# Will this change to a Trainium2 kernel pass its check?

The kernel runs 3 model parts in a row (amd135, samvit, qwen05) on the 8 cores of one Trainium2 chip. It is written with Tile and Bass and kept as a source tree under src/, which a build step joins into one file. The check builds it, runs it in the instruction-level simulator with the race detector on, and compares the outputs with a reference. The source before the change passes.

## The change

~~~diff
--- a/src/amd135/attention.py
+++ b/src/amd135/attention.py
@@ -6,7 +6,7 @@
 from src.common.matmul import accumulate
 from src.common.order import copy_on
 from src.common.routes import PAIR
-BY_ACT = (1, 2, 4, 7, 10)
+BY_ACT = (1, 2, 4, 5, 7, 10)
 BLOCKS = (3, 2, 1, 0)
 SLOTS = (2, 1, 0)
 UNITS = [(j, slot) for j in BLOCKS for slot in SLOTS]
--- a/src/samvit/ffn.py
+++ b/src/samvit/ffn.py
@@ -11,7 +11,7 @@
         self.hT, self.hidT = [a["s.n2.hT"], a["s.other.hT"]], [a[f"s.hid{i}T"] for i in range(2)]
         self.pre, self.hid = ([a[f"s.{n}{i}"] for i in range(2)] for n in ("pre", "hid"))
         self.there, self.back = a["s.there"], a["s.back"]
-        self.ps, self.halves = {}, [0, 0]
+        self.ps, self.sums, self.out = {}, {}, 0
     def do(self, pieces):
         for p in pieces.split():
             getattr(self, p[0])(int(p[1:]))
@@ -46,15 +46,18 @@
         ps, hidT = env.arena.banks("s.ps_down", 7 - i // 2, [P, hi - lo], F32), self.hidT[who]
         w = [env.stream.get(f"s.w_down{g}") for g in range(GROUPS)]
         accumulate(env, ps[:], [(hidT[:, c, :], w[c // BLOCKS][:, c % BLOCKS, lo:hi]) for c in range(hidT.shape[1])])
-        self.halves[who] += 1
-        if who == OTHER:
-            env.dve.tensor_copy(out=self.there[:, lo:hi], in_=ps[:])
-            if self.halves[who] == 2:
-                ffn.share(self.talk, "y", self.there[:], self.back[:])
+        self.sums[i] = ps
+        if len(self.sums) == 4:
+            env.stream.free(*(f"s.w_down{g}" for g in range(GROUPS)))
+    def C(self, i):
+        cols = slice(*column_groups(D)[i % 2])
+        if i < 2:
+            self.env.dve.tensor_copy(out=self.there[:, cols], in_=self.sums[i][:])
+            self.out += 1
         else:
-            env.residual.add(ps[:], slice(lo, hi))
-        if sum(self.halves) == 4:
-            env.stream.free(*(f"s.w_down{g}" for g in range(GROUPS)))
+            self.env.residual.add(self.sums[i][:], cols)
+        if i < 2 and self.out == 2:
+            ffn.share(self.talk, "y", self.there[:], self.back[:])
     def end(self, y, cols):
         env = self.env
         env.dve.tensor_tensor(out=y[:, cols], in0=self.back[:, cols], in1=env.arena["x"][:, cols], op=ALU.add)
--- a/src/schedule.py
+++ b/src/schedule.py
@@ -32,7 +32,7 @@
 from src.samvit.ffn import Ffn
 STAGES = ["setup", *amd_plan.STAGES, *sam_plan.STAGES, *qwen_plan.STAGES]
 LIMIT = 206 * 1024
-FILL = dict(norm="P5", products="A4 F3 A5 F4 D1", turned="F5", scores="D0")
+FILL = dict(norm="A4 P5", products="A5 F3", turn="F4", turned="F5", scores="D1", part1="C1", gather="D0 C0")
 BY_HAND = {ENG.PE, ENG.Activation, ENG.DVE, ENG.SP, ENG.Pool}
 def prepare(env, sbuf, psum):
     bufs = [Buf("x", (P, D), F32, "setup", "q.merge"), *consts.buffers(STAGES[-1]), *root.buffers("setup", STAGES[-1])]
@@ -127,7 +127,7 @@
         env.stream.hold(a["q.all"][:, 0, :].bitcast(BF16))
         handover.store(env, a["a.y"][:], a["a.yall"], env.outs[0])
         for i, (lo, hi) in enumerate(column_groups(SAM_D)):
-            ffn.do(f"D{2 + i}")
+            ffn.do(f"D{2 + i} C{2 + i}")
             ffn.end(a["s.y"], slice(lo, hi))
             handover.rows_to_root(talk, f"y1.{i}", a["s.y"][:, lo:hi], a[f"s.yall{i}"])
         qwen_ffn.run(env)
~~~

## Review

The diff splits the down projection D of src/samvit/ffn.py into a matmul part D and a copy part C, and moves FILL hooks in src/schedule.py. This look reads src/samvit/ffn.py in full: which banks and tiles do A, P, F and D use?

~~~text
$ cat -n src/samvit/ffn.py | sed -n '1,75p'
1	from src.common import ffn, norm
2	from src.common.env import ACT, ALU, BF16, F32, P
3	from src.common.ffn import OTHER, OWN
4	from src.common.matmul import HALF, accumulate, column_groups
5	from src.samvit.config import D, EPS, GROUPS
6	ORDER = ((OWN, 0), (OWN, 1), (OTHER, 0), (OTHER, 1), (OTHER, 2), (OWN, 2))
7	BLOCKS = HALF // P
8	class Ffn:
9	    def __init__(self, env, talk):
10	        self.env, self.talk, a = env, talk, env.arena
11	        self.hT, self.hidT = [a["s.n2.hT"], a["s.other.hT"]], [a[f"s.hid{i}T"] for i in range(2)]
12	        self.pre, self.hid = ([a[f"s.{n}{i}"] for i in range(2)] for n in ("pre", "hid"))
13	        self.there, self.back = a["s.there"], a["s.back"]
14	        self.ps, self.halves = {}, [0, 0]
15	    def do(self, pieces):
16	        for p in pieces.split():
17	            getattr(self, p[0])(int(p[1:]))
18	    def norm(self):
19	        env, col = self.env, lambda n: lambda c: self.env.columns["s"].col(n, c)
20	        norm.ln_features(env, "s.n2", env.arena["x"], col("g_m"), col("b_m"), EPS, (4, 5))
21	    def share(self):
22	        env, x = self.env, self.env.arena["x"]
23	        ffn.share(self.talk, "hT", self.hT[OWN][:], self.hT[OTHER][:])
24	        env.pool.tensor_tensor(out=x[:], in0=x[:], in1=env.arena["s.b_down"][:], op=ALU.add)
25	    def P(self, k):
26	        who, g = ORDER[k]
27	        w, ps = self.env.stream.get(f"s.w_up{g}"), self.env.arena.banks("s.psU", 6 + k % 2, [P, HALF], F32)
28	        accumulate(self.env, ps[:], [(self.hT[who][:, c, :], w[:, c, :]) for c in range(w.shape[1])])
29	        self.ps[k] = ps
30	        if k == len(ORDER) - 1:
31	            self.env.stream.free(*(f"s.w_up{i}" for i in range(GROUPS)))
32	    def A(self, k):
33	        g, pre = ORDER[k][1], self.pre[k % 2]
34	        bias = self.env.arena["s.b_up"][:, g * HALF : (g + 1) * HALF]
35	        self.env.dve.tensor_tensor(out=pre[:], in0=self.ps[k][:], in1=bias, op=ALU.add)
36	        self.env.act.activation(self.hid[k % 2][:], pre[:], ACT.Gelu_apprx_tanh)
37	    def F(self, k):
38	        who, g = ORDER[k]
39	        ps = self.env.arena.banks("s.psH", 5, [P, BLOCKS, P], BF16)
40	        for b in range(BLOCKS):
41	            self.env.pe.transpose(ps[:, b, :], self.hid[k % 2][:, b * P : (b + 1) * P], self.env.consts.ident[:])
42	        self.env.act.copy(self.hidT[who][:, g * BLOCKS : (g + 1) * BLOCKS, :], ps[:])
43	    def D(self, i):
44	        env, who = self.env, (OTHER, OWN)[i // 2]
45	        lo, hi = column_groups(D)[i % 2]
46	        ps, hidT = env.arena.banks("s.ps_down", 7 - i // 2, [P, hi - lo], F32), self.hidT[who]
47	        w = [env.stream.get(f"s.w_down{g}") for g in range(GROUPS)]
48	        accumulate(env, ps[:], [(hidT[:, c, :], w[c // BLOCKS][:, c % BLOCKS, lo:hi]) for c in range(hidT.shape[1])])
49	        self.halves[who] += 1
50	        if who == OTHER:
51	            env.dve.tensor_copy(out=self.there[:, lo:hi], in_=ps[:])
52	            if self.halves[who] == 2:
53	                ffn.share(self.talk, "y", self.there[:], self.back[:])
54	        else:
55	            env.residual.add(ps[:], slice(lo, hi))
56	        if sum(self.halves) == 4:
57	            env.stream.free(*(f"s.w_down{g}" for g in range(GROUPS)))
58	    def end(self, y, cols):
59	        env = self.env
60	        env.dve.tensor_tensor(out=y[:, cols], in0=self.back[:, cols], in1=env.arena["x"][:, cols], op=ALU.add)
~~~

It showed A(k) writes hid[k % 2] and F(k) reads hid[k % 2], so FILL products "A5 F3" names A5 ahead of F3 on one index, 1; P uses bank 6 + k % 2, F bank 5, D banks 7 and 6. From the third file of the diff: where does src/schedule.py set FILL and build the Ffn object?

~~~text
$ cat -n src/schedule.py | sed -n '30,109p'
30	from src.samvit.config import D as SAM_D
31	from src.samvit.early import Early
32	from src.samvit.ffn import Ffn
33	STAGES = ["setup", *amd_plan.STAGES, *sam_plan.STAGES, *qwen_plan.STAGES]
34	LIMIT = 206 * 1024
35	FILL = dict(norm="P5", products="A4 F3 A5 F4 D1", turned="F5", scores="D0")
36	BY_HAND = {ENG.PE, ENG.Activation, ENG.DVE, ENG.SP, ENG.Pool}
37	def prepare(env, sbuf, psum):
38	    bufs = [Buf("x", (P, D), F32, "setup", "q.merge"), *consts.buffers(STAGES[-1]), *root.buffers("setup", STAGES[-1])]
39	    bufs += [*amd_plan.buffers(), *sam_plan.buffers(), *qwen_plan.buffers()]
40	    env.arena = a = Arena(sbuf, psum, bufs, STAGES, LIMIT)
41	    env.stream = Stream(env, a.top, LIMIT - a.top)
42	    env.exchange = Exchange(env)
43	    env.flow = Flow(env, "flow")
44	def run(env):
45	    a = env.arena
46	    env.consts = consts.Consts(env)
47	    for i in range(2):
48	        env.sp.dma_start(out=a[f"a0.x{i}"][:], in_=env.ins["amd135_x"][i * P : (i + 1) * P, :])
49	    amd_setup.inputs(env)
50	    amd, sam, qwen = windows.plan(env)
51	    env.stream.open(amd[0]["first"][:1])
52	    amd_setup.later_inputs(env)
53	    env.stream.open(amd[0]["first"][1:])
54	    env.consts.parity(env)
55	    amd_qkv.warm(env, 10)
56	    env.columns["a"].turn(5)
57	    env.rank_on_sp = env.sp.partition_id()
58	    amd_setup.own_rows(env)
59	    sam_setup.own_columns(env)
60	    env.residual = Residual(env, a["x"])
61	    env.residual.restart(a["a0.xb"][:])
62	    amd_layer(env, 0, amd[0], a["a1.xb"], first_extras)
63	    amd_layer(env, 1, amd[1], a["a.y"], second_extras)
64	    sam_and_qwen(env, sam, qwen)
65	def first_extras(env, stage):
66	    if stage == "sends":
67	        sam_setup.flips(env)
68	        amd_setup.masks(env)
69	    elif stage == "arrivals":
70	        sam_setup.position_bias(env)
71	        amd_setup.tables(env, "own")
72	        env.residual.settle()
73	    elif stage == "attention":
74	        sam_setup.inputs(env)
75	    elif stage == "hidden":
76	        sam_setup.repeat_rows(env)
77	def second_extras(env, stage):
78	    if stage == "arrivals":
79	        env.columns["s"].turn(5)
80	        env.columns["e"].turn(5)
81	    elif stage == "attention":
82	        qwen_setup.inputs(env)
83	def amd_layer(env, l, window, out, extras):
84	    partner = ("n1T", "nst1") if l else ()
85	    targets = [env.arena[f"a{l}.{n}"] for n in (*partner, "v", "qT", "kT", "mixed", "h1T", "fst1", "back")]
86	    with env.exchange.open(targets, (*(("n", "nst") if l else ()), "k", "v", "q", "mix", "hT", "st", "y")) as talk:
87	        values = amd_qkv.run(env, l, talk, lambda: extras(env, "sends"))
88	        extras(env, "arrivals")
89	        env.stream.hold(values[:, 0, :])
90	        env.stream.open(window["attention"])
91	        extras(env, "attention")
92	        amd_attention.run(env, l, talk)
93	        amd_merge.run(env, l, window["merge"])
94	        amd_ffn.run(env, l, talk, out, window["hidden"], lambda: extras(env, "hidden"))
95	def sam_and_qwen(env, sam, qwen):
96	    a = env.arena
97	    names = ("s.kT1", "s.v1", "s.other.hT", "s.back", "a.yall", "s.yall0", "s.yall1", "e.rows", "e.res", "e.parts", "q.all", "q.parts")
98	    sends = ("k", "v", "hT", "y", "y0", "rows", "res", "eparts", "y1.0", "y1.1", "all", "parts")
99	    with env.exchange.open([a[n] for n in names], sends) as talk:
100	        sam_qkv.run(env, talk, a["a.y"], sam["start"], lambda: qwen_setup.turn_cache(env))
101	        env.stream.hold(a["s.v1"][:, :P])
102	        env.stream.open(sam["attention"])
103	        sam_merge.add_bias(env)
104	        sam_attention.run(env)
105	        handover.rows_to_root(talk, "y0", a["a.y"][:], a["a.yall"])
106	        sam_merge.run(env, sam["merge"])
107	        ffn, early = Ffn(env, talk), Early(env, talk)
108	        early.pick_residual()
109	        ffn.norm()
~~~

It showed FILL at line 35 and the Ffn object built at line 107, but the lines stop at 109, so how the fills run is not shown yet. From the hunk at 127: in which order do the lines from 107 on call ffn.do, early and the FILL entries, and where do F0, F1 and A3 stand?

~~~text
$ cat -n src/schedule.py | sed -n '105,150p'
105	        handover.rows_to_root(talk, "y0", a["a.y"][:], a["a.yall"])
106	        sam_merge.run(env, sam["merge"])
107	        ffn, early = Ffn(env, talk), Early(env, talk)
108	        early.pick_residual()
109	        ffn.norm()
110	        early.give_rows(a["s.n2.hT"][:])
111	        ffn.share()
112	        early.give_residual()
113	        env.stream.open(sam["early"], thin=True)
114	        ffn.do("P0 A0 P1")
115	        early.up()
116	        ffn.do("F0 A1")
117	        early.down()
118	        ffn.do("P2 F1 A2 P3 F2 A3 P4")
119	        talk.arrive_at_root([handover.rows_at_root(a["a.yall"], "y0")])
120	        early.arrive(qwen_inputs.residual(env))
121	        fill = lambda slot: ffn.do(FILL.get(slot, ""))
122	        first = qwen_qkv.run(env, fill)
123	        env.stream.open(qwen["input"], first)
124	        env.stream.open(qwen["later"])
125	        qwen_attention.run(env, fill)
126	        qwen_merge.run(env, talk, fill)
127	        env.stream.hold(a["q.all"][:, 0, :].bitcast(BF16))
128	        handover.store(env, a["a.y"][:], a["a.yall"], env.outs[0])
129	        for i, (lo, hi) in enumerate(column_groups(SAM_D)):
130	            ffn.do(f"D{2 + i}")
131	            ffn.end(a["s.y"], slice(lo, hi))
132	            handover.rows_to_root(talk, f"y1.{i}", a["s.y"][:, lo:hi], a[f"s.yall{i}"])
133	        qwen_ffn.run(env)
134	        qwen_output.send(env, talk)
135	        talk.arrive_at_root([handover.rows_at_root(a[f"s.yall{i}"], f"y1.{i}") for i in range(2)])
136	        for i, (lo, hi) in enumerate(column_groups(SAM_D)):
137	            handover.store(env, a["s.y"][:, lo:hi], a[f"s.yall{i}"], env.outs[1][:, lo:hi])
138	        qwen_output.run(env, talk)
~~~

FILL passes stage names such as norm, products, turned and scores, and the diff adds turn, part1 and gather. This look searches src for the code that calls those names: which file runs each hook, and in which order?

~~~text
$ grep -rnE 'FILL|fill\(|filler|\"(norm|products|turn|turned|scores|part1|gather)\"' src
src/qwen05/merge.py:15:    normed(env, "g_m", row[:, :HALF_ROW].bitcast(BF16).rearrange("p (c b) -> p c b", b=MINE), lambda: fill("norm2"))
src/qwen05/merge.py:18:    fill("gather")
src/qwen05/plan.py:15:        b("turn", (P, P), BF16, LOADED, "q.qkv"),
src/qwen05/attention.py:23:        fill(f"part{n}")
src/qwen05/attention.py:42:            fill("turned")
src/qwen05/attention.py:45:    fill("scores")
src/qwen05/qkv.py:8:    first = normed(env, "g_a", hT[:], lambda: fill("norm"))
src/qwen05/qkv.py:18:    fill("products")
src/qwen05/qkv.py:31:    fill("turn")
src/samvit/attention.py:9:TURNS = {"score": 2, "lower": 3, "rise": 2, "turn": 2, "leave": 2}
src/samvit/attention.py:62:            self.go("turn", p)
src/schedule.py:35:FILL = dict(norm="P5", products="A4 F3 A5 F4 D1", turned="F5", scores="D0")
src/schedule.py:121:        fill = lambda slot: ffn.do(FILL.get(slot, ""))
src/common/chain.py:2:    ENGINE = {"score": "pe", "lower": "dve", "rise": "act", "turn": "pe", "mix": "pe"}
src/common/chain.py:3:    READS = {"lower": "score", "rise": "lower", "turn": "rise", "leave": "turn", "mix": "leave"}
src/common/chain.py:4:    FREED = {"score": "lower", "lower": "rise", "rise": "turn", "turn": "leave", "leave": "mix"}
src/amd135/attention.py:13:TURNS = {"score": 2, "lower": 3, "rise": 2, "turn": 2, "leave": 2}
src/amd135/attention.py:83:            self.go("turn", u)
src/amd135/qkv.py:25:        getattr(t, {"k": "product", "q": "product", "v": "product", "T": "turn", "V": "values", "G": "give"}[step[0]])(step[0], int(step[1]))
~~~

Lines 118 to 125 of src/schedule.py run "P2 F1 A2 P3 F2 A3 P4", then norm and products, so A5 now stands between A3 and F3 on hid[1]. Hazards named: overwritten hid1, a PSUM bank held between D and C, late stream frees, engine load of BY_ACT. Which lines declare hid, and which take banks?

~~~text
$ grep -rnE 'hid\{?|s\.hid|banks\(|BY_ACT' src
src/windows.py:14:            hidden=some(first, "down0 down1") + some(second, "k q v"),
src/windows.py:19:            hidden=some(second, "down0 down1") + some(s, "k v"),
src/qwen05/output.py:18:    ps = a.banks("q.psY", 0, [SEQS, CHUNKS, P], BF16)
src/qwen05/inputs.py:10:    ps = a.banks("q.psN", 1, [P, CHUNKS, MINE], F32)
src/qwen05/setup.py:47:            ps = a.banks("q.psK", 4 + (2 * b + h) % 2, [P, half, P], BF16)
src/qwen05/merge.py:10:    ps = a.banks("q.psO", 0, [P, CHUNKS, MINE], F32)
src/qwen05/plan.py:39:        b("hidT", (P, FC, SEQS), BF16, "q.ffn"),
src/qwen05/attention.py:16:            turned = env.arena.banks("q.psP", 6, [P, BLOCKS // 2, MINE * KV, 32], BF16)
src/qwen05/attention.py:31:    new = a.banks("q.Sn", 4, [P, 1], F32)
src/qwen05/attention.py:38:        s.append(a.banks("q.S", n, [P, PART], F32))
src/qwen05/attention.py:57:    ps = a.banks("q.psPn", 5, [MINE, P], BF16)
src/qwen05/attention.py:67:    o = a.banks("q.O", 5, [P, MINE, G], F32)
src/qwen05/attention.py:80:    ps = a.banks("q.psI", 4, [P, MINE * G], F32)
src/qwen05/ffn.py:6:    hidT, part = a["q.hidT"], a["q.part"]
src/qwen05/ffn.py:11:        ps[n] = a.banks(f"q.ps_{n}", 2 + i, [P, FC, SEQS], F32)
src/qwen05/ffn.py:19:        env.dve.tensor_tensor(out=hidT[at], in0=ps["up"][at], in1=a["q.silu"][at], op=ALU.mult)
src/qwen05/ffn.py:21:    out = a.banks("q.ps_down", 4, [P, CHUNKS, SEQS], F32)
src/qwen05/ffn.py:24:        pairs = [(whole[:, fc, cols], hidT[:, fc, :]) for fc in range(FC - 1)]
src/qwen05/ffn.py:25:        pairs.append((rest[:, 0, cols], hidT[: rows_of(FC - 1), FC - 1, :]))
src/qwen05/qkv.py:10:    ps = a.banks("q.psQ", 2, [P, G + 1, MINE], F32)
src/qwen05/qkv.py:16:    psv = a.banks("q.psV", 3, [MINE, P], F32)
src/qwen05/qkv.py:29:    ps = a.banks("q.psR", 0, [P, G + 1, MINE], F32)
src/samvit/setup.py:41:            ps = a.banks("s.psB", k, [P, 4, P], F32)
src/samvit/merge.py:16:    out = project_banks(env, "s.ps_o", 0, mixT, [env.stream.get("s.w_o")])
src/samvit/early.py:11:        names = ("h", "rows", "xs", "res", "pre", "hid", "part", "parts")
src/samvit/early.py:12:        self.h, self.rows, self.xs, self.res, self.pre, self.hid, self.part, self.parts = (a["e." + n] for n in names)
src/samvit/early.py:19:        self.psX = env.arena.banks("e.psX", 1, [P, CHUNKS, SEQS], F32)
src/samvit/early.py:34:        ps = env.arena.banks("e.psE", 0, [P, BLOCKS, SEQS], F32)
src/samvit/early.py:44:        env.act.activation(self.hid[:], self.pre[:], ACT.Gelu_apprx_tanh)
src/samvit/early.py:48:        ps = env.arena.banks("e.psD", 0, [P, CHUNKS, SEQS], F32)
src/samvit/early.py:53:                    last = env.pe.matmul(ps[:, m, :], w[g][:, b, m * P : (m + 1) * P], self.hid[:, i, :], start=i == 0, stop=i == BLOCKS - 1)
src/samvit/early.py:55:        self._by_rank("early_down", products, [ps, self.hid, *w])
src/samvit/plan.py:37:        *(b(f"hid{i}T", (P, FH // P, P), BF16, ffn, DOWN) for i in range(2)),
src/samvit/plan.py:39:        *(b(f"hid{i}", (P, 512), BF16, ffn, HIDDEN) for i in range(2)),
src/samvit/plan.py:51:        b("hid", (P, 3, 16), BF16),
src/samvit/attention.py:18:        self.s = [[a.banks("s.S", 2 * k + i, [P, 2, P], F32) for i in range(2)] for k in range(2)]
src/samvit/attention.py:19:        self.psP = [a.banks("s.psP", 4 + k, [P, 4, P], BF16) for k in range(2)]
src/samvit/attention.py:20:        self.o = a.banks("s.O", 6, [P, HEADS, E], F32)
src/samvit/ffn.py:11:        self.hT, self.hidT = [a["s.n2.hT"], a["s.other.hT"]], [a[f"s.hid{i}T"] for i in range(2)]
src/samvit/ffn.py:12:        self.pre, self.hid = ([a[f"s.{n}{i}"] for i in range(2)] for n in ("pre", "hid"))
(100 lines in all)
~~~

It showed hid0 and hid1 declared as two arena buffers at src/samvit/plan.py line 39, and q.psP in bank 6, q.psPn and q.O in bank 5. From fill("turned"), fill("scores") and fill(f"part{n}") in src/qwen05/attention.py: in which order do D1, C1 and F5 run there, and which banks stand live between D1 and C1?

~~~text
$ cat -n src/qwen05/attention.py | sed -n '9,88p'
9	    s, new = _scores(env, fill)
10	    least, sums, inv = st[:, 26:27], st[:, 30:35], st[:, 36:37]
11	    env.dve.tensor_scalar(out=least, in0=st[:, 25:26], scalar1=-SCALE, scalar2=None, op0=ALU.mult)
12	    for n in range(PARTS):
13	        cols = slice(n * PART, (n + 1) * PART)
14	        env.act.activation(env.arena["q.probs"][:, cols], s[n][:], ACT.Exp, scale=SCALE, bias=least, accum_out=sums[:, n : n + 1])
15	        if n % 2 == 0:
16	            turned = env.arena.banks("q.psP", 6, [P, BLOCKS // 2, MINE * KV, 32], BF16)
17	        _turn(env, n, turned)
18	        if n == 0:
19	            env.act.activation(sums[:, 4:5], new[:], ACT.Exp, scale=SCALE, bias=least)
20	            _new_token(env, sums[:, 4:5])
21	        if n % 2:
22	            _leave(env, n // 2, turned)
23	        fill(f"part{n}")
24	    env.dve.reduce_sum(out=st[:, 35:36], in_=sums, axis=axis.X)
25	    env.dve.reciprocal(out=inv, in_=st[:, 35:36])
26	    env.dve.tensor_scalar(out=env.arena["q.invE"][:], in0=env.arena["q.places"][:], scalar1=inv, scalar2=None, op0=ALU.mult)
27	    _mix(env)
28	def _scores(env, fill):
29	    a, st, axis = env.arena, env.arena["q.st"], env.axis
30	    qT, kT, kn = a["q.qT"], a["q.kT"], a["q.kn"]
31	    new = a.banks("q.Sn", 4, [P, 1], F32)
32	    for b, k in COMBOS:
33	        env.pe.matmul(new[group(b, k), :], qT[half(k), b, :], kn[half(k), b : b + 1], start=True, stop=True)
34	    top, s = st[:, 20:25], []
35	    env.dve.tensor_copy(out=top[:, 4:5], in_=new[:])
36	    for n in range(PARTS):
37	        cols = slice(n * PART, (n + 1) * PART)
38	        s.append(a.banks("q.S", n, [P, PART], F32))
39	        for b, k in COMBOS:
40	            env.pe.matmul(s[n][group(b, k), :], qT[half(k), b, :], kT[half(k), b, cols], start=True, stop=True)
41	        if n == 0:
42	            fill("turned")
43	        env.dve.reduce_max(out=top[:, n : n + 1], in_=s[n][:], axis=axis.X)
44	    ready(env, ACT.Exp)
45	    fill("scores")
46	    env.dve.reduce_max(out=st[:, 25:26], in_=top, axis=axis.X)
47	    return s, new
48	def _turn(env, n, turned):
49	    per = PART // P
50	    for i in range(per):
51	        block = n * per + i
52	        out = turned[:, block % (BLOCKS // 2)].rearrange("p c g -> p (c g)")
53	        env.pe.transpose(out, env.arena["q.probs"][:, block * P : (block + 1) * P], env.consts.ident[:])
54	def _new_token(env, p):
55	    a = env.arena
56	    env.dve.tensor_scalar(out=a["q.pn"][:], in0=a["q.mine"][:], scalar1=p, scalar2=None, op0=ALU.mult)
57	    ps = a.banks("q.psPn", 5, [MINE, P], BF16)
58	    env.pe.transpose(ps[:], a["q.pn"][:], env.consts.ident[:])
59	    env.dve.tensor_copy(out=a["q.pnT"][:], in_=ps[:])
60	def _leave(env, h, turned):
61	    blocks = slice(h * BLOCKS // 2, (h + 1) * BLOCKS // 2)
62	    env.dve.tensor_copy(out=env.arena["q.pT"][:, blocks], in_=turned[:, :, :, :G])
63	def _mix(env):
64	    a, v = env.arena, env.stream.get("q.v")
65	    pT, vn = a["q.pT"], a["q.vn"]
66	    rows = a["q.pnT"][:].rearrange("t (b k g) -> t k b g", b=MINE, k=KV)
67	    o = a.banks("q.O", 5, [P, MINE, G], F32)
68	    for k in range(KV):
69	        env.pe.matmul(o[half(k)], vn[:, half(k)], rows[:, k, :, :G], start=True, stop=False, skip_group_check=True)
70	    for n in range(BLOCKS):
71	        for b, k in COMBOS:
72	            last = n == BLOCKS - 1
73	            env.pe.matmul(o[half(k), b, :], v[:, b, k, n * E : (n + 1) * E], pT[:, n, KV * b + k, :], start=False, stop=last, skip_group_check=True)
74	        if n == BLOCKS // 2:
75	            _spread(env)
76	    inv = a["q.invF"][:].rearrange("p (b g) -> p b g", b=MINE)
77	    env.dve.tensor_tensor(out=a["q.mixT"][:], in0=o[:], in1=inv, op=ALU.mult)
78	def _spread(env):
79	    a = env.arena
80	    ps = a.banks("q.psI", 4, [P, MINE * G], F32)
81	    env.pe.matmul(ps[:], a["q.heads"][:], a["q.invE"][:], start=True, stop=True)
82	    env.dve.tensor_copy(out=a["q.invF"][:], in_=ps[:])
~~~

The search for hid and banks gives src/samvit/plan.py lines 37 and 39 as the places of hid0T, hid1T, hid0 and hid1. How long, in stage names, do the hid, pre, there and back buffers live?

~~~text
$ cat -n src/samvit/plan.py | sed -n '1,60p'
1	from src.common import columns
2	from src.common.arena import Buf
3	from src.common.env import BF16, CORES, F32, P
4	from src.common.matmul import column_groups
5	from src.samvit.config import CHUNKS, D, FH, HEADS
6	STAGES = ["s.qkv", "s.attn", "s.merge", "s.ffn"]
7	LOADED, TURNED = "a0.attn", "a1.qkv"
8	HIDDEN, DOWN = "q.attn", "q.merge"
9	def buffers():
10	    b = lambda n, shape, dtype, first, last=None: Buf("s." + n, shape, dtype, first, last or first)
11	    qkv, attn, merge, ffn = STAGES
12	    return [
13	        *columns.buffers("s", LOADED, TURNED, ffn),
14	        *columns.buffers("eb", "a0.qkv", TURNED, ffn),
15	        *_early(),
16	        b("b_rows", (1, 5 * D + FH), BF16, LOADED, "a0.ffn"),
17	        *(b(f"b_{n}", (P, D), BF16, "a0.ffn", last) for n, last in (("q", qkv), ("k", qkv), ("v", qkv), ("o", merge), ("down", ffn))),
18	        b("b_up", (P, FH), BF16, "a0.ffn", HIDDEN),
19	        b("table", (32, HEADS, 480), BF16, "setup", "a0.qkv"),
20	        b("flips", (32, 4, 32), BF16, "a0.qkv"),
21	        b("bias", (P, HEADS, 2, P), BF16, "a0.qkv", attn),
22	        b("y", (P, D), BF16, DOWN, "q.out"),
23	        *(b(f"yall{i}", (P, CORES - 1, hi - lo), BF16, qkv, "q.out") for i, (lo, hi) in enumerate(column_groups(D))),
24	        b("mixed", (P, D), BF16, attn, merge),
25	        b("mixT", (P, CHUNKS, P), BF16, merge),
26	        b("ast", (P, 64), F32, attn),
27	        b("qT", (P, CHUNKS, P), BF16, qkv, attn),
28	        *(b(f"{n}.sb", (P, D), BF16, qkv) for n in "qk"),
29	        *(b(f"kT{i}", (P, CHUNKS, P), BF16, qkv, ("q.out", attn)[i]) for i in range(2)),
30	        *(b(f"v{i}", (P, D), BF16, qkv, ("q.out", attn)[i]) for i in range(2)),
31	        *(b(f"low{i}", (P, 2, 256), F32, attn) for i in range(3)),
32	        b("seen", (P, 1), BF16, attn),
33	        *(b(f"probs{i}", (P, 2, 256), BF16, attn) for i in range(2)),
34	        *(b(f"pT{i}", (P, 4, P), BF16, attn) for i in range(2)),
35	        *(x for n, s in (("n1", qkv), ("n2", ffn)) for x in (b(n + ".xn", (P, D), BF16, s), b(n + ".hT", (P, CHUNKS, P), BF16, s, "q.out" if n == "n2" else s), b(n + ".stats", (P, 16), F32, s))),
36	        b("other.hT", (P, CHUNKS, P), BF16, qkv, HIDDEN),
37	        *(b(f"hid{i}T", (P, FH // P, P), BF16, ffn, DOWN) for i in range(2)),
38	        *(b(f"pre{i}", (P, 512), F32, ffn, HIDDEN) for i in range(2)),
39	        *(b(f"hid{i}", (P, 512), BF16, ffn, HIDDEN) for i in range(2)),
40	        b("there", (P, D), F32, HIDDEN, "q.out"),
41	        b("back", (P, D), F32, qkv, DOWN),
42	    ]
43	def _early():
44	    b = lambda n, shape, dtype, first="s.ffn", last="q.in": Buf("e." + n, shape, dtype, first, last)
45	    return [
46	        b("h", (P, CHUNKS, 16), BF16, last="q.out"),
47	        b("rows", (P, CHUNKS, 16), BF16, "s.qkv"),
48	        b("xs", (P, CORES, CHUNKS, 2), F32, last="q.out"),
49	        b("res", (P, CHUNKS, 2), F32, "s.qkv"),
50	        b("pre", (P, 3, 16), F32),
51	        b("hid", (P, 3, 16), BF16),
52	        b("part", (P, CORES, CHUNKS, 2), F32, last="q.out"),
53	        b("parts", (P, CORES, CHUNKS, 2), F32, "s.qkv"),
54	        b("y", (P, CHUNKS, 2), BF16, "q.in"),
55	    ]
~~~

The grep placed fill("norm") at line 8, fill("products") at line 18 and fill("turn") at line 31 of src/qwen05/qkv.py. This look reads the file: do those three run in that order, so that A4, A5, F3 and F4 keep the order that FILL gives?

~~~text
$ cat -n src/qwen05/qkv.py | sed -n '1,50p'
1	from src.common.env import ALU, F32, P
2	from src.common.matmul import accumulate
3	from src.qwen05.config import CHUNKS, E, G, KV, MINE, half
4	from src.qwen05.inputs import normed
5	def run(env, fill):
6	    a = env.arena
7	    hT, qk = a["q.hT"], a["q.qk"]
8	    first = normed(env, "g_a", hT[:], lambda: fill("norm"))
9	    wq, wk, wv = (env.stream.get(f"q.w_{n}") for n in "qkv")
10	    ps = a.banks("q.psQ", 2, [P, G + 1, MINE], F32)
11	    for g in range(G):
12	        for k in range(KV):
13	            cols = slice(E * (G * k + g), E * (G * k + g + 1))
14	            accumulate(env, ps[half(k), g, :], [(wq[:, c, cols], hT[:, c, :]) for c in range(CHUNKS)])
15	    accumulate(env, ps[:, G, :], [(wk[:, c, :], hT[:, c, :]) for c in range(CHUNKS)])
16	    psv = a.banks("q.psV", 3, [MINE, P], F32)
17	    accumulate(env, psv[:], [(hT[:, c, :], wv[:, c, :]) for c in range(CHUNKS)])
18	    fill("products")
19	    env.stream.free("q.w_q", "q.w_k", "q.w_v")
20	    bias = env.columns["q"].some("b_qk", G + 1)
21	    env.dve.tensor_tensor(out=qk[:], in0=ps[:], in1=bias.unsqueeze(2).broadcast_to([P, G + 1, MINE]), op=ALU.add)
22	    env.dve.tensor_tensor(out=a["q.vn"][:], in0=psv[:], in1=a["q.b_v"][:], op=ALU.add)
23	    _turn(env, fill)
24	    return first
25	def _turn(env, fill):
26	    a = env.arena
27	    qk, qkb, t = a["q.qk"], a["q.qkb"], a["q.qkt"]
28	    env.act.copy(qkb[:], qk[:])
29	    ps = a.banks("q.psR", 0, [P, G + 1, MINE], F32)
30	    env.pe.matmul(ps[:].rearrange("p g b -> p (g b)"), a["q.turn"][:], qkb[:].rearrange("p g b -> p (g b)"), start=True, stop=True)
31	    fill("turn")
32	    cos, sin = env.columns["q"].col("cos", 0), env.columns["q"].col("sin", 0)
33	    env.dve.tensor_scalar(out=t[:], in0=ps[:], scalar1=sin, scalar2=None, op0=ALU.mult)
34	    out = a["q.qT"][:, :, :G].rearrange("p b g -> p g b")
35	    env.dve.scalar_tensor_tensor(out=out, in0=qk[:, :G, :], scalar=cos, in1=t[:, :G, :], op0=ALU.mult, op1=ALU.add)
36	    env.dve.scalar_tensor_tensor(out=a["q.kn"][:], in0=qk[:, G, :], scalar=cos, in1=t[:, G, :], op0=ALU.mult, op1=ALU.add)
~~~

It showed norm, products, turn in that code order; the look at src/qwen05/attention.py showed turned, scores, part1 and banks 0 to 6, and plan.py has hid0 and hid1 live to q.attn. So D1 holds bank 7 to C1. The first hunk alters BY_ACT. From that name: which copies does unit 5 move in src/amd135/attention.py?

~~~text
$ cat -n src/amd135/attention.py | sed -n '1,80p'
1	from src.amd135.config import E, KEYS, MINE, SCALE, heads, key_blocks, query, rows
2	from src.common import softmax
3	from src.common.activate import ready
4	from src.common.chain import Chain
5	from src.common.env import ACT, BF16, CORES, F32, P
6	from src.common.matmul import accumulate
7	from src.common.order import copy_on
8	from src.common.routes import PAIR
9	BY_ACT = (1, 2, 4, 7, 10)
10	BLOCKS = (3, 2, 1, 0)
11	SLOTS = (2, 1, 0)
12	UNITS = [(j, slot) for j in BLOCKS for slot in SLOTS]
13	TURNS = {"score": 2, "lower": 3, "rise": 2, "turn": 2, "leave": 2}
14	class Causal(Chain):
15	    def __init__(self, env, l):
16	        super().__init__(env, len(UNITS), TURNS)
17	        a, pre = env.arena, f"a{l}."
18	        self.kT, self.v, self.qT, self.st = (a[pre + n] for n in ("kT", "v", "qT", "ast"))
19	        some = lambda n, count: [a[f"{pre}{n}{i}"] for i in range(count)]
20	        self.low, self.probs, self.pT, self.out = some("low", 3), some("probs", 2), some("pT", 2), some("mix", 4)
21	        self.s = [a.banks(pre + "S", 2 * k, [P, KEYS], F32) for k in range(2)]
22	        self.psP = [a.banks(pre + "psP", 4 + k, [P, 8, P], BF16) for k in range(2)]
23	        self.o = [a.banks(pre + "O", 6 + k, [P, MINE, E], F32) for k in range(2)]
24	        self.mask, self.finished = a["a.mask"], {}
25	    def keys(self, u):
26	        return key_blocks(*UNITS[u]) * P
27	    def col(self, u, k):
28	        j, i = UNITS[u]
29	        c = 16 * j + 4 * k + i
30	        return self.st[:, c : c + 1]
31	    def leaver(self, u):
32	        return "act" if u in BY_ACT else "dve"
33	    def _products(self, u):
34	        j, slot = UNITS[u]
35	        part, n, out = rows(slot), key_blocks(j, slot), []
36	        for b in range(0, n, 4):
37	            e = min(b + 4, n)
38	            args = (self.s[u % 2][:, b * P : e * P], self.qT[part, query(j, slot), :], self.kT[part, b:e, :])
39	            out.append(lambda args=args: self.env.pe.matmul(*args, start=True, stop=True))
40	        return out
41	    def score(self, u):
42	        return [m() for m in self._products(u)][-1]
43	    def score_pair(self, u):
44	        self.flow.wait("pe", *(self.marks["lower"][w - 2] for w in (u, u + 1) if w >= 2))
45	        steps = [m for pair in zip(self._products(u), self._products(u + 1)) for m in pair]
46	        last = [m() for m in steps][-1]
47	        self.marks["score"][u] = self.marks["score"][u + 1] = ("pe", self.flow.mark("pe", last))
48	    def lower(self, u):
49	        n = self.keys(u)
50	        mask = self.mask[:, int(UNITS[u][1] == 1), KEYS - n :]
51	        return softmax.masked_low(self.env, self.s[u % 2][:, :n], mask, self.low[u % 3][:, :n], self.col(u, 0), SCALE)
52	    def rise(self, u):
53	        n = self.keys(u)
54	        return softmax.exponentials(self.env, self.low[u % 3][:, :n], self.col(u, 0), self.probs[u % 2][:, :n], self.col(u, 1))
55	    def turn(self, u):
56	        for b in range(key_blocks(*UNITS[u])):
57	            m = self.env.pe.transpose(self.psP[u % 2][:, b, :], self.probs[u % 2][:, b * P : (b + 1) * P], self.env.consts.ident[:])
58	        return m
59	    def leave(self, u):
60	        n = key_blocks(*UNITS[u])
61	        return copy_on(self.env, self.leaver(u), self.pT[u % 2][:, :n, :], self.psP[u % 2][:, :n, :])
62	    def mix(self, u):
63	        j, slot = UNITS[u]
64	        pairs = [(self.pT[u % 2][:, b, :], self.v[:, b, rows(slot)]) for b in range(key_blocks(j, slot))]
65	        return accumulate(self.env, self.o[j % 2][:, slot, :], pairs, last=True)
66	    def go_mix(self, u):
67	        j, slot = UNITS[u]
68	        self.go("mix", u, *([self.finished[j + 2]] if slot == SLOTS[0] and j + 2 in self.finished else []))
69	    def finish(self, j):
70	        st, last = self.st[:, 16 * j : 16 * j + 16], UNITS.index((j, SLOTS[-1]))
71	        self.flow.wait("dve", self.marks["mix"][last], self.marks["rise"][last])
72	        self.flow.follow("dve", self.env.dve.reciprocal(out=st[:, 8:11], in_=st[:, 4:7]))
73	        inv = st[:, 8 : 8 + MINE].unsqueeze(2).broadcast_to([P, MINE, E])
74	        m = softmax.scale_heads(self.env, self.out[j][:], self.o[j % 2][:], inv)
75	        self.finished[j] = ("dve", self.flow.mark("dve", m))
76	    def order(self):
77	        self.score_pair(0)
78	        self.go("lower", 0), self.go("lower", 1)
79	        self.go("score", 2)
80	        self.go("lower", 2)
~~~

The grep put fill("gather") at line 18 of src/qwen05/merge.py, where D0 and C0 now run and C0 sends y late. This look reads that file: which bank, send or arrival stands before line 18, and is D0 in bank 7 free of q.psO?

~~~text
$ cat -n src/qwen05/merge.py | sed -n '1,40p'
1	from src.common.activate import ready
2	from src.common.env import ACT, ALU, BF16, F32, P
3	from src.common.matmul import accumulate
4	from src.qwen05.config import CHUNKS, G, HALF_ROW, MINE
5	from src.qwen05.inputs import normed, residual
6	def run(env, talk, fill):
7	    a = env.arena
8	    x, row, mixT = residual(env), a["q.row"], a["q.mixT"]
9	    w = env.stream.get("q.w_o")
10	    ps = a.banks("q.psO", 0, [P, CHUNKS, MINE], F32)
11	    for m in range(CHUNKS):
12	        accumulate(env, ps[:, m, :], [(w[:, g, m * P : (m + 1) * P], mixT[:, :, g]) for g in range(G)])
13	    env.stream.free("q.w_o")
14	    env.dve.tensor_tensor(out=x, in0=ps[:], in1=x, op=ALU.add)
15	    normed(env, "g_m", row[:, :HALF_ROW].bitcast(BF16).rearrange("p (c b) -> p c b", b=MINE), lambda: fill("norm2"))
16	    ready(env, ACT.Silu)
17	    talk.gather("all", a["q.all"][:], row[:], "R p f -> S p R f")
18	    fill("gather")
~~~

C0 calls ffn.share(self.talk, "y", ...) after gather, where the old D0 called it after scores, so the order of sends changes. From talk and share: which src lines define the sends and arrivals, and do they keep one semaphore per name?

~~~text
$ grep -rnE 'def (share|send|swap|give|arrive|arrive_at_root|open|rows_to_root|gather|trade|banks|free|_claim)|semaphore|\.sem|wait_ge|then_inc' src/common
src/common/handover.py:3:def rows_to_root(talk, name, y, gathered):
src/common/chain.py:28:                done.setdefault((self.flow.sems[engine], count), []).extend(t[:] for t in some)
src/common/arena.py:54:    def banks(self, name, first, shape, dtype):
src/common/flow.py:5:        self.sems = {n: env.tc.alloc_semaphore(f"{name}_{n}") for n in self.engines}
src/common/flow.py:11:        ins.then_inc(self.sems[engine], 1)
src/common/flow.py:17:                self.engines[engine].wait_ge(self.sems[other], count)
src/common/flow.py:21:        self.engines[engine].wait_ge(self.sems[engine], count)
src/common/flow.py:23:        return {(self.sems[e], self.count[e]): [t[:] for t in ts] for e, ts in tiles.items()}
src/common/stream.py:27:        self.sems = [env.tc.alloc_semaphore(f"load{i}") for i in range(DEPTH)]
src/common/stream.py:46:    def open(self, loads, gate=None, thin=False):
src/common/stream.py:59:        env, sem = self.env, self.sems[self.count % DEPTH]
src/common/stream.py:68:                    queues[i % len(queues)].dma_start(out=tile[part], in_=source).then_inc(sem, LANDED)
src/common/stream.py:71:        self.thin = self.thin or [self.env.tc.alloc_semaphore(f"thin{i}") for i in range(2)]
src/common/stream.py:75:                    sp.wait_ge(self.thin[c % 2], LANDED * (c // 2))
src/common/stream.py:76:                sp.dma_start(out=tile[:, c : c + 1], in_=load.source[:, c : c + 1]).then_inc(self.thin[c % 2], LANDED)
src/common/stream.py:80:    def free(self, *names):
src/common/consts.py:27:        sem = env.tc.alloc_semaphore("parity")
src/common/consts.py:31:                    env.pool.memset(self.odd[:, k : k + 1], 128.0 * value).then_inc(sem, 1)
src/common/ffn.py:5:def share(talk, name, mine, theirs, last=False):
src/common/exchange.py:22:        self.arrive = dict(zip(names, cc.sems))
src/common/exchange.py:23:        self.local, self.spread = cc.sems[len(names) :]
src/common/exchange.py:25:    def send(self, name, moves, width=PAIR, last=False):
src/common/exchange.py:33:    def arrive_at_root(self, waits, last=False):
src/common/exchange.py:44:        end = lambda ap: bass.Dst(ap, rid=at.rid, pnc=at.pnc, write_sem=self.arrive[name].sem)
src/common/exchange.py:46:    def gather(self, name, dst, src, pattern):
src/common/exchange.py:57:    def open(self, outs, names):
~~~

Unit 5 moves its leave copy to ACT through copy_on; banks stay 4 + u % 2. Line 17 of merge.py gathers "all" before D0 and C0, and exchange.py line 22 keeps one arrival semaphore per name. From class Causal(Chain): does src/common/chain.py take the engine of leave from leaver, both for its waits and its marks?

~~~text
$ cat -n src/common/chain.py | sed -n '1,60p'
1	class Chain:
2	    ENGINE = {"score": "pe", "lower": "dve", "rise": "act", "turn": "pe", "mix": "pe"}
3	    READS = {"lower": "score", "rise": "lower", "turn": "rise", "leave": "turn", "mix": "leave"}
4	    FREED = {"score": "lower", "lower": "rise", "rise": "turn", "turn": "leave", "leave": "mix"}
5	    def __init__(self, env, units, turns):
6	        self.env, self.flow, self.units, self.turns = env, env.flow, units, turns
7	        self.marks = {s: {} for s in (*self.ENGINE, "leave")}
8	    def engine(self, stage, u):
9	        return self.ENGINE.get(stage) or self.leaver(u)
10	    def leaver(self, u):
11	        raise NotImplementedError
12	    def go(self, stage, u, *more):
13	        if not 0 <= u < self.units:
14	            return
15	        e, need = self.engine(stage, u), list(more)
16	        if stage in self.READS:
17	            need.append(self.marks[self.READS[stage]][u])
18	        if stage in self.FREED and u >= self.turns[stage]:
19	            need.append(self.marks[self.FREED[stage]][u - self.turns[stage]])
20	        self.flow.wait(e, *need)
21	        self.marks[stage][u] = (e, self.flow.mark(e, getattr(self, stage)(u)))
22	    def section(self, name, order, tiles):
23	        done = {}
24	        with self.env.tc.tile_critical(name=name, done=done):
25	            self.flow.begin()
26	            order()
27	            for (engine, count), some in tiles():
28	                done.setdefault((self.flow.sems[engine], count), []).extend(t[:] for t in some)
~~~

The chain takes the engine of leave from leaver(u) at line 9 and uses it for both the wait and the mark, lines 15 to 21, so unit 5 on ACT still waits for its own turn and for the mix of unit 3. What weighs most stays the A5 ahead of F3 in products. Does the check report wrong outputs, or something earlier?

## Verdict

1. The change moves unit 5's leave copy to ACT, splits D into matmul D and copy C, and reorders FILL.
2. BY_ACT: chain.py lines 9 and 15-21 derive wait and mark from the engine that leaver names, so the copy keeps its orders. Flow's code was not read.
3. Bank 7: D1 runs at scores, C1 at part1, D0 and C0 at gather. attention.py of qwen05 uses banks 0 to 6 and merge.py line 10 bank 0, so D1's sum survives until C1, and D0 follows C1.
4. Stream: s.w_down is freed when four sums exist, after D3, as before.
5. The share of y now follows the gather of "all" (merge.py line 17). exchange.py line 22 pairs arrival semaphores with names; the bodies of send and gather were not read, so the shared local and spread semaphores stay open, a smaller risk.
6. Buffers hid0 and hid1 live to q.attn (plan.py lines 8 and 39); F5 runs there.
7. Main risk: A(k) writes hid[k % 2], F(k) reads it (ffn.py lines 32-42). schedule.py line 118 runs A3, which fills hid[1]. Before, products ran F3 and then A5. Now do() runs A5 first, overwriting hid[1], then F3 transposes A5's block (OWN, 2) into OTHER's group 1, and F5 reads the same block correctly. Program order makes this an ordered overwrite, likely no race. OTHER's down projection, D0 and D1, is wrong, and it reaches the partner through y.

Forecast: wrong values.

## The check

~~~text
tile_stack_amd135_samvit_qwen05.py: 51 modules, 1956 lines
Relative error of output 0 in the simulator: 6.340e-03
Relative error of output 1 in the simulator: 1.947e-01
Relative error of output 2 in the simulator: 8.552e-03
E   AssertionError: relative error 1.946524e-01 > 2e-2 in output 1
E   assert 0.194652384698941 < 0.02
1 failed
~~~

## Finding the cause

The check reports relative error 1.947e-01 in output 1 against 2e-2, with outputs 0 and 2 at 6.340e-03 and 8.552e-03, so the wrong values stay within output 1. This patch swaps the two pieces of products in FILL. Does output 1 come within the limit, and do the other moves of the change hold?

In src/samvit/ffn.py A(k) writes hid[k % 2] (line 36) and F(k) transposes hid[k % 2] (line 41). Line 118 of src/schedule.py ends "F2 A3 P4", so hid[1] holds A3, block (OTHER, 1). The changed FILL at line 35 of src/schedule.py sets products="A5 F3", and do() runs the pieces left to right. A5 overwrites hid[1] with block (OWN, 2), then F3 puts that block in group 1 of the partner's hidT. D0 and D1 multiply it, C0 sends the sums as y, and the partner adds it at ffn.end. The old FILL ran F3 ahead of A5.

~~~diff
--- a/src/schedule.py
+++ b/src/schedule.py
@@ -32,7 +32,7 @@
 from src.samvit.ffn import Ffn
 STAGES = ["setup", *amd_plan.STAGES, *sam_plan.STAGES, *qwen_plan.STAGES]
 LIMIT = 206 * 1024
-FILL = dict(norm="A4 P5", products="A5 F3", turn="F4", turned="F5", scores="D1", part1="C1", gather="D0 C0")
+FILL = dict(norm="A4 P5", products="F3 A5", turn="F4", turned="F5", scores="D1", part1="C1", gather="D0 C0")
 BY_HAND = {ENG.PE, ENG.Activation, ENG.DVE, ENG.SP, ENG.Pool}
 def prepare(env, sbuf, psum):
     bufs = [Buf("x", (P, D), F32, "setup", "q.merge"), *consts.buffers(STAGES[-1]), *root.buffers("setup", STAGES[-1])]
~~~

The check should pass: F3 reads A3's block before A5 overwrites hid[1], F5 reads A5's block later, and output 1 should fall below 2e-2, likely near the size of the other two errors, which should stay at 6.340e-03 and 8.552e-03.

~~~text
tile_stack_amd135_samvit_qwen05.py: 51 modules, 1956 lines
Relative error of output 0 in the simulator: 6.340e-03
Relative error of output 1 in the simulator: 7.968e-03
Relative error of output 2 in the simulator: 8.552e-03
1 passed
~~~

## Why

In src/samvit/ffn.py, A(k) writes hid[k % 2] and F(k) transposes that same tile into hidT. The changed FILL in src/schedule.py gave products="A5 F3", and do() runs pieces left to right. A5 therefore replaced A3's block in hid[1] before F3 read it, so F3 put the block of (OWN, 2) where group 1 of OTHER belonged. D0 and D1 multiply that hidT, and their sums are shared as y. The changed kernel failed in output 1 alone, at 1.947e-01 against 2e-2. Swapping only these two pieces brought output 1 to 7.968e-03 and the check passed, which isolates their order as the cause.

In the source before the change and in the version that passed, F3 stood ahead of the A5 that rewrites its hid tile; the failing order put A5 ahead of F3.

Read before the verdict: src/samvit/ffn.py:1-75, src/schedule.py:30-109, src/schedule.py:105-150, src/qwen05/attention.py:9-88, src/samvit/plan.py:1-60, src/qwen05/qkv.py:1-50, src/amd135/attention.py:1-80, src/qwen05/merge.py:1-40, src/common/chain.py:1-60.
